# Will this change to a Trainium2 kernel pass its check?

The kernel runs 3 model parts in a row (qformer, siglip, santa) on the 8 cores of one Trainium2 chip. It is written with Tile and Bass and kept as a source tree under src/, which a build step joins into one file. The check builds it, runs it in the instruction-level simulator with the race detector on, and compares the outputs with a reference. The source before the change passes.

## The change

~~~diff
--- a/src/common/attend.py
+++ b/src/common/attend.py
@@ -88,9 +88,9 @@
         self.diag, self.pT = put("a_diag", [128, 4, 128], BF), put("a_pT", [128, 24, 128], BF)
         self.maxes, self.recip = put("a_maxes", [128, 8], F32), put("a_recip", [128, 512], F32)
         self.tensors = [self.diag, self.pT, self.maxes, self.recip]
-    def meet(self, s, *more):
-        s.dve.meet(self.diag, self.maxes, self.recip, *more)
-        s.act.meet(self.pT)
+    def meet(self, s, rings, *more):
+        s.dve.meet(self.diag, self.maxes, self.recip, *rings.rows, *rings.outputs, *more)
+        s.act.meet(self.pT, self.recip, *rings.shifted, *rings.sums)
     def views(self, units, tiles):
         weights = self.pT[:, 0 : units * tiles, :].rearrange("p (u t) q -> p u t q", t=tiles)
         return self.diag, weights, self.maxes, self.recip
--- a/src/common/exchange.py
+++ b/src/common/exchange.py
@@ -16,7 +16,9 @@
         self.c.wait_inc(self.sem[name], inc, acquire=[got[:]])
     def gather(self, name, got, given):
         self._send(name, got, given, repeat="R p f -> S p R f")
-    def gather_rows(self, name, got, given):
+    def gather_rows(self, name, got, given, behind):
+        gpsimd = self.k.nc.gpsimd
+        gpsimd.keepalive_nop([gpsimd.lower_ap(behind[:])])
         self._send(name, got, given, repeat="R p f -> S (R p) f")
     def scatter(self, name, got, given):
         self._send(name, got, given, rearrange="R p S f -> S p R f")
--- a/src/common/norm.py
+++ b/src/common/norm.py
@@ -7,10 +7,10 @@
     def __init__(self, put):
         self.cen, self.out, self.sq = put("n_cen", [128, 288], F32), put("n_out", [128, 288], F32), put("n_sq", [128, 288], BF)
         self.near, self.rstd = put("n_near", [128, 288], BF), put("n_rstd", [128, 32], F32)
-    def meet(self, s, *more):
-        s.dve.meet(self.near, self.cen, self.sq, *more)
-        s.act.meet(self.rstd)
-        s.pool.meet(self.out)
+    def meet(self, s, bank, *more):
+        s.dve.meet(self.near, self.cen, self.sq, self.out, self.rstd, bank, *more)
+        s.act.meet(self.rstd, bank + 1)
+        s.pool.meet(self.out, self.cen)
 def total(k, ps, xb, r):
     def make(view):
         out = r[:] if view is None else view
--- a/src/common/setup.py
+++ b/src/common/setup.py
@@ -15,25 +15,21 @@
         s.hand(k.warm.source, b)
         nc.vector.wait_ge(k.eye_sem, 16)
         s.dve.did(nc.vector.tensor_copy(c.ident[:], c.id32[:]))
-    act.preload_act_table_set("natural_log_exp_and_others")
     with Section(k, "setup") as s:
-        for view, source in qformer_load.first_vectors(k, k.stack):
+        k.act_pid = act.partition_id()
+        for view, source in qformer_load.own_vectors(k, p, k.stack, half):
             act.dma_start(out=view, in_=source).then_inc(k.setup_sem, 16)
+        s.counted(k.setup_sem, 16 * len(k.stack.parts), k.stack.raw)
+        act.preload_act_table_set("natural_log_exp_and_others")
         k.pid = sp.partition_id()
-        parts = qformer_load.own_vectors(k, p, k.stack, half)
-        weights = qformer_load.own_weights(k, p)
-        for i, (t, view, source) in enumerate(weights):
-            if i == 2:
-                for v, x in parts:
-                    sp.dma_start(out=v, in_=x).then_inc(k.setup_sem, 16)
-            sp.dma_start(out=view, in_=source).then_inc(k.w_sems[i], 16)
-            s.counted(k.w_sems[i], 16, t)
-        s.counted(k.setup_sem, 16 * len(k.stack.parts), k.stack.raw)
+        for sem, (t, view, source) in zip(k.w_sems, qformer_load.own_weights(k, p)):
+            sp.dma_start(out=view, in_=source).then_inc(sem, 16)
+            s.counted(sem, 16, t)
         c.fill(k, s)
         heads.zeros(k, s, p)
         s.pool.settle()
         s.pool.did(nc.gpsimd.memset(k.stack3.raw[:], 0.0))
-        qformer_load.later_vectors(k, p, k.stack2)
+    qformer_load.later_vectors(k, p, k.stack2)
 def more_vectors(k, name, queue, sem, stack, extra=()):
     parts = [*stack.parts, *[x for _, *xs in extra for x in xs]]
     with Section(k, name) as s:
--- a/src/qformer/inputs.py
+++ b/src/qformer/inputs.py
@@ -11,9 +11,9 @@
         s.dve.wait(a)
         marks.append(s.dve.did(nc.vector.tensor_copy(xT[:, :, slots, tokens], ps.rearrange("p j (c i) -> p j c i", c=slots.stop - slots.start))))
     return marks
-def turn_own(k, s, p, bank):
+def turn_own(k, s, p, bank, vectors):
     ps, ins = turn_blocks(k, [p.x_own[:, 128 * j : 128 * j + 128] for j in range(6)], bank, 32)
     a = s.pe.did(ins)
-    s.dve.wait(a)
+    s.dve.wait(a, vectors)
     return s.dve.did(k.nc.vector.tensor_tensor(p.xb[:], ps, k.wide("q_b_o", 32), ALU.add))
 
--- a/src/qformer/layer.py
+++ b/src/qformer/layer.py
@@ -22,49 +22,46 @@
     k.x.scatter("mix0", p.mix_got[0][:], p.mix_give[:])
 def first_out(k, p):
     with Section(k, "q_out0") as s:
-        k.norm.meet(s, p.r, p.x_give, p.xb, p.memT)
+        k.norm.meet(s, 1, 0, p.r, p.x_give, p.xb, p.memT)
         s.pe.meet(p.w_o, 0, 1, 2)
-        own = inputs.turn_own(k, s, p, 3)
         a = memory.turn(k, s, p)
+        b = k.stack2.turn(k, s, 4)
+        own = inputs.turn_own(k, s, p, 3, b)
+        s.pool.wait(b)
         s.pe.wait(a)
         keys = lambda b, *tiles: memory.keys(k, s, p, b, tiles)
+        keys(0, 0, 1)
+        a = keys(0, 2, 3)
+        memory.keys_out(k, s, p, 0, a)
         ps, a = project(k, s, lambda c: p.w_o[:, c, :], lambda c: p.mix_got[0][:, c, :], 8, 6, 0)
         marks = []
-        def rest(s):
-            marks.append(keys(0, 2, 3))
-            memory.keys_out(k, s, p, 0, marks[-1])
-            marks.append(keys(1, 0, 1, 2, 3))
-        fill = [lambda s: keys(0, 0), lambda s: keys(0, 1), rest]
-        residual.close(k, s, p, ps, (a, own), ("q_g_a", "q_b_a", None), fill)
+        fill = [lambda s: keys(1, 0), lambda s: keys(1, 1), lambda s: marks.append(keys(1, 2, 3))]
+        residual.close(k, s, p, ps, (a, own), ("q_g_a", "q_b_a", "q_b_co"), fill)
         memory.keys_out(k, s, p, 1, marks[-1])
     k.x.gather("x0", p.x_all[0][:], p.x_give[:].rearrange("p j t -> p (j t)"))
     k.x.scatter("k", p.kT[:], p.k_give[:])
 def cross_queries(k, p):
     with Section(k, "q_cross_q") as s:
         s.pe.meet(p.w_cq, *MEMORY)
-        a = k.stack2.turn(k, s, 4)
-        s.dve.wait(a)
-        s.dve.did(k.nc.vector.tensor_tensor(p.xb[:], p.xb[:], k.wide("q_b_co", 32), ALU.add))
-        s.pool.wait(a)
         a = heads.mask_bias(k, s, p, "q_b_cq", 1)
         s.act.wait(a)
         memory.values(k, s, p, 0)
+        memory.values(k, s, p, 1)
         cross_attention.queries(k, s, p)
-        memory.values(k, s, p, 1)
     k.x.scatter("v", p.v[:], p.v_give[:])
 def cross_half(k, p):
     with Section(k, "q_cross") as s:
-        k.attn.meet(s, p.mix_give)
+        k.attn.meet(s, CROSS, p.mix_give)
         s.pe.meet(p.kT, *CROSS.banks())
         cross_attention.run(k, s, p)
+        warm(k, 12)
     k.x.scatter("mix1", p.mix_got[1][:], p.mix_give[:])
 def second_out(k, p):
     with Section(k, "q_out1") as s:
-        k.norm.meet(s, p.r, p.x_give, p.xb)
+        k.norm.meet(s, 1, 0, p.r, p.x_give, p.xb)
         s.pe.meet(p.w_co, 0, 1, 2)
-        warm(k, 8)
         ps, a = project(k, s, lambda c: p.w_co[:, c, :], lambda c: p.mix_got[1][:, c, :], 8, 6, 0)
-        fill = [lambda s: warm(k, 2), lambda s: warm(k, 3), lambda s: warm(k, 14)]
+        fill = [lambda s: warm(k, 2), lambda s: warm(k, 3), lambda s: warm(k, 21)]
         residual.close(k, s, p, ps, (a,), ("q_g_c", "q_b_c", "q_b_down"), fill)
         k.nc.scalar.preload_act_table_set("gelu_apprx_tanh_and_others")
     k.x.gather("x1", p.x_all[1][:], p.x_give[:].rearrange("p j t -> p (j t)"))
@@ -72,17 +69,18 @@
     with Section(k, "q_ffn") as s:
         beside(s)
         s.pe.meet(p.w_up, p.w_down, *range(7))
-        s.act.meet(p.hid, p.y_give)
-        s.dve.meet(p.y_give)
+        s.act.meet(p.hid, p.y_give, 0, 1, 2, 3, 5)
+        s.dve.meet(p.y_give, 4, 6)
         marks = up(k, s, p.w_up, lambda j: blocks_of(p.x_all[1], 32, j), 6, BLOCKS, lambda m: k.col("q_b_up", m), p.hid, (0, 1, 2))
         marks = down(k, s, p.w_down, p.hid, marks, 6, BLOCKS, p.y_give, (3, 4, 5))
         s.hand(p.y_give, *marks)
         k.nc.scalar.preload_act_table_set("natural_log_exp_and_others")
         k.stack3.turn(k, s, 6)
-        warm(k, 12)
+        warm(k, 16)
     k.x.scatter("y", p.y_got[:], p.y_give[:])
 def close(k, s, p):
-    k.norm.meet(s, p.r, p.y0T)
+    k.norm.meet(s, 1, 0, 3, 4, p.r, p.xb, p.y0T)
+    s.act.meet(4)
     s.pe.meet(*range(5))
     ps = k.arena.bank(0)[:, 0:192]
     a = s.pe.did(fold(k.nc, k.consts.ident, ps, p.y_got))
--- a/src/qformer/load.py
+++ b/src/qformer/load.py
@@ -3,16 +3,12 @@
     return bass.ds(pid // 2 * 192 + pid % 2 * 64, 128)
 def blocks(k, name):
     return k.ins["qformer_" + name].rearrange("(j p) c -> p j c", p=128)
-def first_vectors(k, stack):
-    for n in ("b_o", "g_a", "b_a"):
-        stack.add("q_" + n, k.ins["qformer_" + n][:], 6)
-    return list(stack.parts)
 def own_vectors(k, p, stack, half):
-    own, n = own_columns(k.pid), len(stack.parts)
+    own = own_columns(k.act_pid)
     for name in ("b_k", "b_q"):
         stack.add("q_" + name, k.ins["qformer_" + name][own], 1)
-    stack.add("mask", half[k.pid, :], 1)
-    return stack.parts[n:]
+    stack.add("mask", half[k.act_pid, :], 1)
+    return stack.parts
 def own_weights(k, p):
     own = own_columns(k.pid)
     parts = [(t, t[:], blocks(k, n)[:, :, own]) for n, t in (("w_k", p.w_k), ("w_q", p.w_q), ("w_v", p.w_v))]
@@ -20,7 +16,7 @@
 def later_vectors(k, p, stack):
     i = k.ins
     stack.add("q_b_cq", i["qformer_b_cq"][own_columns(k.pid)], 1)
-    for n in ("b_co", "g_c", "b_c", "b_down", "g_m", "b_m"):
+    for n in ("b_o", "g_a", "b_a", "b_co", "g_c", "b_c", "b_down", "g_m", "b_m"):
         stack.add("q_" + n, i["qformer_" + n][:], 6)
     stack.add("q_b_up", i["qformer_b_up"][:], 3)
 def memory_rows(k, p, st):
@@ -30,19 +26,19 @@
     return [(t[:], k.ins["qformer_x"][lo:hi, :]) for t, (lo, hi) in zip(p.x_nat, ((0, 96), (96, 176), (176, 256)))]
 def first(k, p, st):
     x = k.ins["qformer_x"]
-    st.load(p.x_own, (p.x_own[0:12, :], x[bass.ds(k.pid * 12, 12), :]), (p.x_own[12:32, :], x[bass.ds(k.pid * 20 + 96, 20), :]))
     st.load(p.mem_nat, (p.mem_nat[:], k.ins["qformer_mem"][:, :]))
     memory_rows(k, p, st)
+    for half, t in enumerate(p.w_ck):
+        st.load(t, (t[:], blocks(k, "w_ck")[:, :, 384 * half : 384 * half + 384]))
+    st.load(p.x_own, (p.x_own[0:12, :], x[bass.ds(k.pid * 12, 12), :]), (p.x_own[12:32, :], x[bass.ds(k.pid * 20 + 96, 20), :]))
     out_weights(k, "w_o", p.w_o, st)
 def out_weights(k, name, t, st):
     src = k.ins["qformer_" + name].rearrange("(j r) c -> r j c", r=192)
     st.load(t, *[(t[:, e::2, :], src[64 * e : 64 * e + 128, :, :]) for e in range(2)])
-def memory(k, p, st):
-    for name, pair in (("w_ck", p.w_ck), ("w_cv", p.w_cv)):
-        for half, t in enumerate(pair):
-            st.load(t, (t[:], blocks(k, name)[:, :, 384 * half : 384 * half + 384]))
-        if name == "w_ck":
-            st.load(p.w_cq, (p.w_cq[:], blocks(k, "w_cq")[:, :, own_columns(k.pid)]))
+def cross(k, p, st):
+    st.load(p.w_cq, (p.w_cq[:], blocks(k, "w_cq")[:, :, own_columns(k.pid)]))
+    for half, t in enumerate(p.w_cv):
+        st.load(t, (t[:], blocks(k, "w_cv")[:, :, 384 * half : 384 * half + 384]))
 def late(k, p, st):
     out_weights(k, "w_co", p.w_co, st)
     st.load(p.w_up, (p.w_up[:], blocks(k, "w_up")))
--- a/src/santa/layer.py
+++ b/src/santa/layer.py
@@ -1,4 +1,5 @@
 from src.common.lines import Section
+from src.common.warm import warm
 from src.santa import attention, keys, projections
 def turn_keys(k, p):
     with Section(k, "t_keys") as s:
@@ -11,20 +12,23 @@
         s.counted(dma, 16 * 12, p.v_nat, p.v_new)
     with Section(k, "t_queries") as s:
         s.pe.meet(p.w_q, 4, 5)
-        s.dve.meet(p.q_give)
-        s.act.meet(p.q_give)
+        s.dve.meet(p.q_give, 4)
+        s.act.meet(p.q_give, 5)
         projections.queries(k, s, p)
+        warm(k, 8)
     k.x.scatter("t_q", p.q_got[:, 0:8, :], p.q_give[:])
     with Section(k, "t_attention") as s:
-        s.dve.meet(k.attn.maxes, k.attn.recip, p.diag, p.mix_give)
-        s.act.meet(p.pT)
+        s.dve.meet(k.attn.maxes, k.attn.recip, p.diag, p.mix_give, 0, 1, 2, 6)
+        s.act.meet(p.pT, k.attn.recip, 3, 4, 5)
         s.pe.meet(p.kT, *range(7))
         attention.run(k, s, p)
+        warm(k, 14)
     k.x.gather("t_mix", p.mix_all[:], p.mix_give[:])
 def out_half(k, p):
     nc, ones, ident = k.nc, k.consts.ones, k.consts.ident
     with Section(k, "t_out") as s:
-        s.dve.meet(p.y)
+        s.dve.meet(p.y, 0)
+        s.pe.meet(p.w_o, 0)
         ps = k.arena.bank(0)[0:96, 0:256]
         nc.tensor.matmul(ps, lhsT=ones[0:1, 0:96], rhs=p.rows[:, 128:384], start=True, stop=False)
         res = p.res_got[:].rearrange("p c (b i) -> p (c b) i", i=2)
--- a/src/schedule.py
+++ b/src/schedule.py
@@ -41,7 +41,7 @@
         self.eye_sem, self.setup_sem, self.v_row_sem = (tc.alloc_semaphore(n) for n in ("eye", "setup", "v_row"))
         self.vector_sems = [tc.alloc_semaphore(f"vectors{i}") for i in range(2)]
         self.consts, self.norm, self.attn = Consts(self, put), Norm(put), Scratch(put)
-        self.stack, self.stack2, self.stack3 = Stack(put, "stack", 21), Stack(put, "stack2", 40), Stack(put, "stack3", 100)
+        self.stack, self.stack2, self.stack3 = Stack(put, "stack", 3), Stack(put, "stack2", 58), Stack(put, "stack3", 100)
         columns = Columns(self.stack, self.stack2, self.stack3)
         self.col, self.wide = columns.col, columns.wide
         self.stream, self.warm = Stream(self), Warm(put, BF)
@@ -56,14 +56,14 @@
         siglip_residual.enter(k, sec, s, p.y0T, a)
     k.x.gather("s_x0", s.x_all[0][:], siglip.flat(s.x_give))
     natural(k, "y0_rows", p.y0T, p.y0, 6, (3,))
-    k.x.gather_rows("y0", k.y0_all[:, :], p.y0[:])
+    k.x.gather_rows("y0", k.y0_all[:, :], p.y0[:], behind=s.x_all[0])
 def last(k, s, t):
     with Section(k, "s_end") as sec:
         santa_residual.enter(k, sec, t, s.y1T, siglip.close(k, sec, s))
     k.x.gather("t_h", t.h_all[:], siglip.flat(t.h_give))
     k.x.scatter("t_res", t.res_got[:], t.res_give[:].rearrange("p (s f) -> p s f", s=8))
     natural(k, "y1_rows", s.y1T, s.y1, 9, (4, 5))
-    k.x.gather_rows("y1", k.y1_all[:, :], s.y1[:])
+    k.x.gather_rows("y1", k.y1_all[:, :], s.y1[:], behind=t.h_all)
 def run(tc, ins, outs):
     k = State(tc, ins, outs)
     m, st = k.memory, k.stream
@@ -72,9 +72,9 @@
         k.x = Exchanges(k, NAMES, [*p.shared(), *s.shared(), *t.shared(), k.y0_all, k.y1_all])
         setup(k, p)
         qformer_load.first(k, p, st)
-        qformer_load.memory(k, p, st)
+        more_vectors(k, "vectors2", k.nc.sync, k.vector_sems[0], k.stack2)
+        qformer_load.cross(k, p, st)
         qformer.self_half(k, p)
-        more_vectors(k, "vectors2", k.nc.sync, k.vector_sems[0], k.stack2)
         siglip_load.out_rest(k, st)
         qformer.first_out(k, p)
         st.after(p.x_all[0])
--- a/src/siglip/layer.py
+++ b/src/siglip/layer.py
@@ -13,15 +13,15 @@
     return t[:].rearrange("p j t -> p (j t)")
 def attention(k, p):
     with Section(k, "s_attention") as s:
-        k.attn.meet(s, p.mix_give, p.qk)
-        s.act.meet(p.qk, p.v)
+        k.attn.meet(s, ATTEND, p.mix_give, p.ext_give, p.qk)
+        s.act.meet(p.qk, p.v, 5)
         s.pe.meet(p.w_qkv, *range(7))
         heads.run(k, s, p)
-        warm(k, 10)
+        warm(k, 14)
     k.x.scatter_heads("s_mix", p.mix_got, p.mix_give, p.ext_give)
 def out(k, p):
     with Section(k, "s_out") as s:
-        k.norm.meet(s, p.r, p.x_give, p.xb)
+        k.norm.meet(s, 1, 0, p.r, p.x_give, p.xb)
         s.pe.meet(*p.w_o, 0, 1, 2)
         ps, a = project(k, s, lambda c: p.w_o[c // 4][:, c % 4, :] if c < 8 else p.w_o[1][:, 4, :], lambda c: p.mix_got[:, c, :], 9, 9, 0)
         residual.middle(k, s, p, ps, a)
@@ -32,16 +32,16 @@
 def ffn(k, p):
     with Section(k, "s_ffn") as s:
         s.pe.meet(p.w_up, p.w_down, *range(7))
-        s.act.meet(p.hid, p.y_give)
-        s.dve.meet(p.y_give)
+        s.act.meet(p.hid, p.y_give, 0, 1, 2, 3, 5)
+        s.dve.meet(p.y_give, 4, 6)
         marks = up(k, s, p.w_up, lambda j: blocks_of(p.x_all[1], 32, j), 9, FF_BLOCKS, lambda m: bias(k, m), p.hid, (0, 1, 2))
         marks = down(k, s, p.w_down, p.hid, marks, 9, FF_BLOCKS, p.y_give, (3, 4, 5, 6))
         s.hand(p.y_give, *marks)
         k.nc.scalar.preload_act_table_set("natural_log_exp_and_others")
-        warm(k, 12)
+        warm(k, 16)
     k.x.scatter("s_y", p.y_got[:], p.y_give[:])
 def close(k, s, p):
-    k.norm.meet(s, p.y1T)
+    k.norm.meet(s, 1, 0, p.y1T, p.xb)
     s.pe.meet(0, 1, 2)
     ps = k.arena.bank(0)[:, 0:288]
     a = s.pe.did(fold(k.nc, k.consts.ident, ps, p.y_got))
~~~

## Review

The diff moves the stack2 turn into q_out0 and moves later_vectors out of the setup Section, and it changes which queue fills k.stack. This look asks where each stack, vectors semaphore, setup_sem and w_sems is filled, waited on and turned across src/.

~~~text
$ grep -rnE 'stack[23]?\b|setup_sem|w_sems|vector_sems|more_vectors|act_pid|k\.pid\b|own_vectors|later_vectors|first_vectors' src
src/schedule.py:8:from src.common.setup import more_vectors, setup
src/schedule.py:41:        self.eye_sem, self.setup_sem, self.v_row_sem = (tc.alloc_semaphore(n) for n in ("eye", "setup", "v_row"))
src/schedule.py:42:        self.vector_sems = [tc.alloc_semaphore(f"vectors{i}") for i in range(2)]
src/schedule.py:44:        self.stack, self.stack2, self.stack3 = Stack(put, "stack", 21), Stack(put, "stack2", 40), Stack(put, "stack3", 100)
src/schedule.py:45:        columns = Columns(self.stack, self.stack2, self.stack3)
src/schedule.py:49:        self.w_sems = [tc.alloc_semaphore(f"w{i}") for i in range(4)]
src/schedule.py:77:        more_vectors(k, "vectors2", k.nc.sync, k.vector_sems[0], k.stack2)
src/schedule.py:89:        extra = [*siglip_load.vectors(k, k.stack3), *santa_load.vectors(k, t, k.stack3)]
src/schedule.py:90:        more_vectors(k, "vectors3", k.nc.sync, k.vector_sems[1], k.stack3, extra)
src/common/setup.py:20:        for view, source in qformer_load.first_vectors(k, k.stack):
src/common/setup.py:21:            act.dma_start(out=view, in_=source).then_inc(k.setup_sem, 16)
src/common/setup.py:22:        k.pid = sp.partition_id()
src/common/setup.py:23:        parts = qformer_load.own_vectors(k, p, k.stack, half)
src/common/setup.py:28:                    sp.dma_start(out=v, in_=x).then_inc(k.setup_sem, 16)
src/common/setup.py:29:            sp.dma_start(out=view, in_=source).then_inc(k.w_sems[i], 16)
src/common/setup.py:30:            s.counted(k.w_sems[i], 16, t)
src/common/setup.py:31:        s.counted(k.setup_sem, 16 * len(k.stack.parts), k.stack.raw)
src/common/setup.py:35:        s.pool.did(nc.gpsimd.memset(k.stack3.raw[:], 0.0))
src/common/setup.py:36:        qformer_load.later_vectors(k, p, k.stack2)
src/common/setup.py:37:def more_vectors(k, name, queue, sem, stack, extra=()):
src/common/setup.py:38:    parts = [*stack.parts, *[x for _, *xs in extra for x in xs]]
src/common/setup.py:42:        s.counted(sem, 16 * len(parts), stack.raw, *[t for t, *_ in extra])
src/qformer/layer.py:15:        a = k.stack.turn(k, s, 6)
src/qformer/layer.py:45:        a = k.stack2.turn(k, s, 4)
src/qformer/layer.py:81:        k.stack3.turn(k, s, 6)
src/qformer/load.py:6:def first_vectors(k, stack):
src/qformer/load.py:8:        stack.add("q_" + n, k.ins["qformer_" + n][:], 6)
src/qformer/load.py:9:    return list(stack.parts)
src/qformer/load.py:10:def own_vectors(k, p, stack, half):
src/qformer/load.py:11:    own, n = own_columns(k.pid), len(stack.parts)
src/qformer/load.py:13:        stack.add("q_" + name, k.ins["qformer_" + name][own], 1)
src/qformer/load.py:14:    stack.add("mask", half[k.pid, :], 1)
src/qformer/load.py:15:    return stack.parts[n:]
src/qformer/load.py:17:    own = own_columns(k.pid)
src/qformer/load.py:20:def later_vectors(k, p, stack):
src/qformer/load.py:22:    stack.add("q_b_cq", i["qformer_b_cq"][own_columns(k.pid)], 1)
src/qformer/load.py:24:        stack.add("q_" + n, i["qformer_" + n][:], 6)
src/qformer/load.py:25:    stack.add("q_b_up", i["qformer_b_up"][:], 3)
src/qformer/load.py:33:    st.load(p.x_own, (p.x_own[0:12, :], x[bass.ds(k.pid * 12, 12), :]), (p.x_own[12:32, :], x[bass.ds(k.pid * 20 + 96, 20), :]))
src/qformer/load.py:45:            st.load(p.w_cq, (p.w_cq[:], blocks(k, "w_cq")[:, :, own_columns(k.pid)]))
(51 lines in all)
~~~

The grep showed the turns of stack, stack2 and stack3 at src/qformer/layer.py:15, 45 and 81, and stack filled only through lines 20-31 of src/common/setup.py. This read asks what the sections around those turns meet, wait on and use, in the file that the diff changes most.

~~~text
$ cat -n src/qformer/layer.py | sed -n '1,80p'
1	from concourse import mybir
2	from src.common.ffn import down, up
3	from src.common.lines import Section
4	from src.common.matmul import blocks_of, fold
5	from src.common.out_proj import project
6	from src.common.warm import warm
7	from src.qformer import cross_attention, heads, inputs, memory, residual, self_attention
8	from src.qformer.plan import CROSS, MEMORY, SELF
9	ALU = mybir.AluOpType
10	BLOCKS = (128, 128, 128)
11	def self_half(k, p):
12	    with Section(k, "q_self") as s:
13	        warm(k, 5)
14	        marks = inputs.turn_x(k, s, p)
15	        a = k.stack.turn(k, s, 6)
16	        for line in (s.act, s.dve, s.pool):
17	            line.wait(a)
18	        b = heads.mask_bias(k, s, p, "q_b_q", 0)
19	        s.act.wait(b)
20	        self_attention.run(k, s, p, self_attention.project(k, s, p, marks))
21	        warm(k, 4)
22	    k.x.scatter("mix0", p.mix_got[0][:], p.mix_give[:])
23	def first_out(k, p):
24	    with Section(k, "q_out0") as s:
25	        k.norm.meet(s, p.r, p.x_give, p.xb, p.memT)
26	        s.pe.meet(p.w_o, 0, 1, 2)
27	        own = inputs.turn_own(k, s, p, 3)
28	        a = memory.turn(k, s, p)
29	        s.pe.wait(a)
30	        keys = lambda b, *tiles: memory.keys(k, s, p, b, tiles)
31	        ps, a = project(k, s, lambda c: p.w_o[:, c, :], lambda c: p.mix_got[0][:, c, :], 8, 6, 0)
32	        marks = []
33	        def rest(s):
34	            marks.append(keys(0, 2, 3))
35	            memory.keys_out(k, s, p, 0, marks[-1])
36	            marks.append(keys(1, 0, 1, 2, 3))
37	        fill = [lambda s: keys(0, 0), lambda s: keys(0, 1), rest]
38	        residual.close(k, s, p, ps, (a, own), ("q_g_a", "q_b_a", None), fill)
39	        memory.keys_out(k, s, p, 1, marks[-1])
40	    k.x.gather("x0", p.x_all[0][:], p.x_give[:].rearrange("p j t -> p (j t)"))
41	    k.x.scatter("k", p.kT[:], p.k_give[:])
42	def cross_queries(k, p):
43	    with Section(k, "q_cross_q") as s:
44	        s.pe.meet(p.w_cq, *MEMORY)
45	        a = k.stack2.turn(k, s, 4)
46	        s.dve.wait(a)
47	        s.dve.did(k.nc.vector.tensor_tensor(p.xb[:], p.xb[:], k.wide("q_b_co", 32), ALU.add))
48	        s.pool.wait(a)
49	        a = heads.mask_bias(k, s, p, "q_b_cq", 1)
50	        s.act.wait(a)
51	        memory.values(k, s, p, 0)
52	        cross_attention.queries(k, s, p)
53	        memory.values(k, s, p, 1)
54	    k.x.scatter("v", p.v[:], p.v_give[:])
55	def cross_half(k, p):
56	    with Section(k, "q_cross") as s:
57	        k.attn.meet(s, p.mix_give)
58	        s.pe.meet(p.kT, *CROSS.banks())
59	        cross_attention.run(k, s, p)
60	    k.x.scatter("mix1", p.mix_got[1][:], p.mix_give[:])
61	def second_out(k, p):
62	    with Section(k, "q_out1") as s:
63	        k.norm.meet(s, p.r, p.x_give, p.xb)
64	        s.pe.meet(p.w_co, 0, 1, 2)
65	        warm(k, 8)
66	        ps, a = project(k, s, lambda c: p.w_co[:, c, :], lambda c: p.mix_got[1][:, c, :], 8, 6, 0)
67	        fill = [lambda s: warm(k, 2), lambda s: warm(k, 3), lambda s: warm(k, 14)]
68	        residual.close(k, s, p, ps, (a,), ("q_g_c", "q_b_c", "q_b_down"), fill)
69	        k.nc.scalar.preload_act_table_set("gelu_apprx_tanh_and_others")
70	    k.x.gather("x1", p.x_all[1][:], p.x_give[:].rearrange("p j t -> p (j t)"))
71	def ffn(k, p, beside):
72	    with Section(k, "q_ffn") as s:
73	        beside(s)
74	        s.pe.meet(p.w_up, p.w_down, *range(7))
75	        s.act.meet(p.hid, p.y_give)
76	        s.dve.meet(p.y_give)
77	        marks = up(k, s, p.w_up, lambda j: blocks_of(p.x_all[1], 32, j), 6, BLOCKS, lambda m: k.col("q_b_up", m), p.hid, (0, 1, 2))
78	        marks = down(k, s, p.w_down, p.hid, marks, 6, BLOCKS, p.y_give, (3, 4, 5))
79	        s.hand(p.y_give, *marks)
80	        k.nc.scalar.preload_act_table_set("natural_log_exp_and_others")
~~~

The lines of src/qformer/layer.py show that q_out0 meets banks 0, 1 and 2 on PE and that q_cross_q had turned stack2 into bank 4 after meeting MEMORY. This read of the Section imported at line 3 asks what meet, wait, hand and counted really do for tiles and for bank numbers.

~~~text
$ cat -n src/common/lines.py | sed -n '1,75p'
1	import re
2	class Line:
3	    def __init__(self, engine, sem, psum):
4	        self.engine, self.sem, self.psum, self.n = engine, sem, psum, 0
5	    def did(self, ins):
6	        ins.then_inc(self.sem, 1)
7	        self.n += 1
8	        return self, self.n
9	    def wait(self, *marks):
10	        for line, n in marks:
11	            self.engine.wait_ge(line.sem, n)
12	    def meet(self, *tensors):
13	        tensors = [self.psum[t] if isinstance(t, int) else t for t in tensors]
14	        self.engine.clobber_nop([self.engine.lower_ap(t[:]) for t in tensors])
15	    def settle(self):
16	        if self.n:
17	            self.engine.wait_ge(self.sem, self.n)
18	class Section:
19	    def __init__(self, k, name):
20	        self.k, self.name, self.done, self.handed = k, name, {}, set()
21	        nc, psum = k.nc, k.arena.psum
22	        engines = {"pe": nc.tensor, "act": nc.scalar, "dve": nc.vector, "pool": nc.gpsimd}
23	        self.pe, self.act, self.dve, self.pool = (Line(e, k.sems[n], psum) for n, e in engines.items())
24	        self.lines = self.pe, self.act, self.dve, self.pool
25	    def hand(self, tensor, *marks):
26	        tensor = self.k.arena.psum[tensor] if isinstance(tensor, int) else tensor
27	        for line, n in marks:
28	            self.done.setdefault((line.sem, n), []).append(tensor[:])
29	        self.handed.add(tensor.name)
30	    def counted(self, sem, total, *tensors):
31	        self.done[(sem, total)] = [t[:] for t in tensors]
32	        self.handed.update(t.name for t in tensors)
33	    def __enter__(self):
34	        self.guard = self.k.tc.tile_critical(name=self.name, done=self.done)
35	        self.guard.__enter__()
36	        return self
37	    def __exit__(self, kind, value, trace):
38	        if kind is None:
39	            tensors = self.k.arena.tensors
40	            for line in self.lines:
41	                if not line.n:
42	                    continue
43	                body = " ".join(str(i) for i in self.k.nc.cur_bb.bb.instructions if str(i.engine) == str(line.engine.engine))
44	                named = dict.fromkeys(re.findall(r"sym_ap\(([^)]*)\)", body))
45	                rest = [tensors[n][:] for n in named if n in tensors and n not in self.handed]
46	                self.done.setdefault((line.sem, line.n), []).extend(rest)
47	        return self.guard.__exit__(kind, value, trace)
~~~

The previous grep gave the calls to turn and add on the stacks, not their bodies. This look asks where Stack and Columns are defined, where the sections and meets stand, and which banks the MEMORY, SELF and CROSS plans name, since the diff moves the turn of stack2 into bank 4 ahead of the keys.

~~~text
$ grep -rnE 'class |def (turn|add|col|wide|keys|values|keys_out|close|mask_bias|warm|banks)\b|\.meet\(|MEMORY|CROSS|SELF|ATTEND|arena\.bank\(|Section\(' src
src/schedule.py:25:class Memory:
src/schedule.py:34:class State:
src/schedule.py:54:    with Section(k, "q_end") as sec:
src/schedule.py:61:    with Section(k, "s_end") as sec:
src/common/turn.py:5:    ps = k.arena.bank(bank, BF)[:, 0 : n * rows].rearrange("p (j r) -> p j r", r=rows)
src/common/turn.py:12:    ps = k.arena.bank(bank, BF)[0:cols, 0 : 128 * n]
src/common/norm.py:6:class Norm:
src/common/norm.py:11:        s.dve.meet(self.near, self.cen, self.sq, *more)
src/common/norm.py:12:        s.act.meet(self.rstd)
src/common/norm.py:13:        s.pool.meet(self.out)
src/common/norm.py:27:    mean, var = (k.arena.bank(b)[:, 0:width] for b in (bank, bank + 1))
src/common/warm.py:2:class Warm:
src/common/warm.py:5:def warm(k, n):
src/common/warm.py:7:        k.nc.tensor.matmul(k.arena.bank(BANK), lhsT=k.consts.ones[:], rhs=k.warm.source[:], start=True, stop=True)
src/common/arena.py:6:class Arena:
src/common/arena.py:31:class Region:
src/common/rows_out.py:4:    with Section(k, name) as s:
src/common/lines.py:2:class Line:
src/common/lines.py:18:class Section:
src/common/stream.py:7:class Stream:
src/common/setup.py:7:    with Section(k, "tokens") as s:
src/common/setup.py:19:    with Section(k, "setup") as s:
src/common/setup.py:39:    with Section(k, name) as s:
src/common/consts.py:4:class Consts:
src/common/vectors.py:3:class Stack:
src/common/vectors.py:8:    def add(self, name, src, rows, width=128, start=0, spread=None):
src/common/vectors.py:18:    def turn(self, k, s, bank):
src/common/vectors.py:19:        ps = k.arena.bank(bank, BF)[:, 0 : self.rows]
src/common/vectors.py:23:class Columns:
src/common/vectors.py:28:    def col(self, name, i=0, parts=128, start=0):
src/common/vectors.py:31:    def wide(self, name, width, lo=0, hi=None):
src/common/ffn.py:8:        ps = k.arena.bank(banks[m % len(banks)])[0:n, 0:256]
src/common/ffn.py:21:        ps = k.arena.bank(banks[i % len(banks)])[:, 0 : 256 * n]
src/common/out_proj.py:5:    ps = k.arena.bank(bank)[:, 0 : nb * 32].rearrange("p (j t) -> p j t", t=32)
src/common/exchange.py:2:class Exchanges:
src/common/exchange.py:23:    def close(self):
src/common/attend.py:6:class Rings:
src/common/attend.py:9:    def banks(self):
src/common/attend.py:26:            ps = k.arena.bank(rings.rows[i % len(rings.rows)])[:, 0 : 128 * each]
src/common/attend.py:43:            ps = k.arena.bank(rings.shifted[i % len(rings.shifted)])[:, 0 : 128 * each]
(135 lines in all)
~~~

The read showed that meet issues a clobber_nop on the given engine, that wait is a bare semaphore wait and that Section runs inside tile_critical; the grep was cut off before the plans and memory code. The wait at src/qformer/layer.py:29 takes the mark that memory.turn returns, a count that takes in the earlier mark of turn_own at line 27 as well. Which banks do turn, keys and keys_out use, and in what order?

~~~text
$ cat -n src/qformer/memory.py | sed -n '1,60p'
1	from src.common.matmul import chain
2	from src.common.turn import turn_blocks
3	from src.qformer.plan import MEMORY
4	def starts(c):
5	    return c // 2 * 192 + c % 2 * 64
6	def turn(k, s, p):
7	    for bank, (lo, hi) in zip(MEMORY, ((0, 8), (8, 11))):
8	        ps, ins = turn_blocks(k, [p.mem_nat[:, 128 * j : 128 * j + 128] for j in range(lo, hi)], bank, 128)
9	        a = s.pe.did(ins)
10	        s.dve.wait(a)
11	        a = s.dve.did(k.nc.vector.tensor_copy(p.memT[:, lo:hi, :], ps))
12	    return a
13	def keys(k, s, p, b, tiles):
14	    nc, ps = k.nc, k.arena.bank(MEMORY[b])
15	    for t in tiles:
16	        at, here = starts(4 * b + t), ps[:, 128 * t : 128 * t + 128]
17	        w, col = p.w_ck[at // 384], at % 384
18	        chain(nc, here, [(w[:, j, col : col + 128], p.memT[:, j, :]) for j in range(11)], stop=False)
19	        ins = nc.tensor.matmul(here, lhsT=p.rows[:, at : 128 + at], rhs=k.consts.ones[0:1, :], start=False, stop=True)
20	    return s.pe.did(ins)
21	def keys_out(k, s, p, b, ready):
22	    s.act.wait(ready)
23	    ps = k.arena.bank(MEMORY[b])
24	    a = s.act.did(k.nc.scalar.copy(p.k_give[:, 4 * b : 4 * b + 4, :], ps.rearrange("p (s r) -> p s r", r=128)))
25	    s.hand(MEMORY[b], a)
26	def values(k, s, p, b):
27	    nc = k.nc
28	    ps = k.arena.bank(MEMORY[b])[:, 0:384]
29	    chain(nc, ps, [(p.memT[:, j, :], p.w_cv[b][:, j, :]) for j in range(11)], stop=False)
30	    a = s.pe.did(nc.tensor.matmul(ps, lhsT=k.consts.ones[0:1, :], rhs=p.rows[:, 768 + 384 * b : 1152 + 384 * b], start=False, stop=True))
31	    give = p.v_give[:].rearrange("p (j e) c -> p j e c", e=2)
32	    s.act.wait(a)
33	    for e in range(2):
34	        s.act.did(nc.scalar.copy(give[:, 2 * b : 2 * b + 2, e, :], ps.rearrange("p (j c) -> p j c", c=192)[:, :, 64 * e : 64 * e + 128]))
~~~

The read showed that turn and keys both use MEMORY[0] and MEMORY[1], and that turn's last mark is a DVE copy. Whether these banks collide with bank 3 of turn_own, bank 4 of stack2's turn, the norm banks or the queries decides the hazard: which numbers do the plans hold?

~~~text
$ grep -rnE '^(MEMORY|CROSS|SELF|ATTEND|BANK|FF_BLOCKS)|Rings\(|bank\(|banks|psum|k\.norm|meet\(self|turn_own|mask_bias|queries\(' src/qformer
src/qformer/self_attention.py:11:    kps, qps = a.bank(3)[:, 0:256], a.bank(4)[:, 0:256]
src/qformer/self_attention.py:12:    vps = a.bank(5)[:, 0:256].rearrange("p (t c) -> p t c", c=128)
src/qformer/self_attention.py:18:    units = heads.queries(k, s, p, qps, m, "q_b_q", 0)
src/qformer/layer.py:18:        b = heads.mask_bias(k, s, p, "q_b_q", 0)
src/qformer/layer.py:25:        k.norm.meet(s, p.r, p.x_give, p.xb, p.memT)
src/qformer/layer.py:27:        own = inputs.turn_own(k, s, p, 3)
src/qformer/layer.py:42:def cross_queries(k, p):
src/qformer/layer.py:49:        a = heads.mask_bias(k, s, p, "q_b_cq", 1)
src/qformer/layer.py:52:        cross_attention.queries(k, s, p)
src/qformer/layer.py:58:        s.pe.meet(p.kT, *CROSS.banks())
src/qformer/layer.py:63:        k.norm.meet(s, p.r, p.x_give, p.xb)
src/qformer/layer.py:85:    k.norm.meet(s, p.r, p.y0T)
src/qformer/layer.py:87:    ps = k.arena.bank(0)[:, 0:192]
src/qformer/inputs.py:14:def turn_own(k, s, p, bank):
src/qformer/plan.py:3:SELF = Rings(rows=(0, 1), shifted=(2, 3), sums=(5,), outputs=(4,))
src/qformer/plan.py:4:CROSS = Rings(rows=(0, 1), shifted=(2, 3), sums=(5,), outputs=(4, 6))
src/qformer/plan.py:5:MEMORY = (6, 5)
src/qformer/memory.py:14:    nc, ps = k.nc, k.arena.bank(MEMORY[b])
src/qformer/memory.py:23:    ps = k.arena.bank(MEMORY[b])
src/qformer/memory.py:28:    ps = k.arena.bank(MEMORY[b])[:, 0:384]
src/qformer/heads.py:4:def queries(k, s, p, ps, ready, name, which):
src/qformer/heads.py:19:def mask_bias(k, s, p, name, which):
src/qformer/cross_attention.py:6:def queries(k, s, p):
src/qformer/cross_attention.py:7:    ps = k.arena.bank(3)[:, 0:256]
src/qformer/cross_attention.py:9:    heads.queries(k, s, p, ps, a, "q_b_cq", 1)
~~~

The plan gives MEMORY as (6, 5), and src/qformer/cross_attention.py:7 puts the cross queries in bank 3, so keys in 6 and 5 share no bank with turn_own in 3 or stack2's turn in 4. The diff reorders st.load calls of the Stream named at src/schedule.py:47 in its context; what queue, semaphore and count does each load use?

~~~text
$ cat -n src/common/stream.py | sed -n '1,45p'
1	SLOTS = 8
2	RUN = 768
3	def chunks(n, run=RUN):
4	    parts = -(-n // run)
5	    cuts = [n * i // parts for i in range(parts + 1)]
6	    return [slice(a, b) for a, b in zip(cuts, cuts[1:])]
7	class Stream:
8	    def __init__(self, k):
9	        self.k, self.turn, self.gate = k, 0, None
10	        self.ring = [k.tc.alloc_semaphore(f"ring{i}") for i in range(SLOTS)]
11	    def load(self, tensor, *parts, reads=(), run=RUN):
12	        sem, nc = self.ring[self.turn % SLOTS], self.k.nc
13	        self.turn += 1
14	        gate, self.gate = self.gate, None
15	        tensors = [t[:] for t in (tensor, gate, *reads) if t is not None]
16	        pieces = [(v[..., c], x[..., c]) for v, x in parts for c in chunks(v.shape[-1], run)]
17	        with self.k.tc.tile_critical(name=f"load{self.turn}", done={(sem, 16 * len(pieces)): tensors}):
18	            if gate is not None:
19	                nc.sync.keepalive_nop([nc.sync.lower_ap(gate[:])])
20	            for view, source in pieces:
21	                nc.sync.dma_start(out=view, in_=source).then_inc(sem, 16)
22	    def after(self, buffer):
23	        self.gate = buffer
~~~

Each load takes the next of 8 ring semaphores with a completion count of 16 per piece, and starts with a keepalive_nop on SP where after() has set a gate; the diff moves the loads of x_own, mem_nat, the memory rows, w_ck and w_o among those slots, while w_cq and w_cv keep theirs. What do the pages say tile_critical does with a reused semaphore, with a nop inside it, and with waits at its entry?

~~~text
$ grep -rnE 'tile_critical|clobber_nop|keepalive_nop' docs
(library or docs, not printed)
~~~

The grep pointed to the page on Tile, docs/trainium-docs/programming-models/02-tile.md, lines 118 to 180, for critical sections. This read asks there when each engine waits for the tensors of a section with done, what a nop in the body changes, and how a semaphore may serve several sections.

~~~text
$ cat -n docs/trainium-docs/programming-models/02-tile.md | sed -n '116,190p'
(library or docs, not printed)
~~~

For a section with done=, the page says that Tile holds a body instruction back for prior work on the tensors it uses, takes counts relative to where the section begins, and keeps increments of a listed semaphore behind the count of the section before; ordering inside one body, also within one engine, is left to the kernel. Stack2's columns are now made and read in one body: which engines read them, and who else calls the changed meets?

~~~text
$ grep -rnE 'wide\(|k\.col\(|norm\.meet|attn\.meet|ATTEND|^BANK|def (finish|close|middle|enter|total|normal|shift|apply|scale)|norm\.[a-z]+\(' src
src/common/norm.py:14:def total(k, ps, xb, r):
src/common/warm.py:1:BANK = 7
src/common/vectors.py:31:    def wide(self, name, width, lo=0, hi=None):
src/common/exchange.py:23:    def close(self):
src/qformer/self_attention.py:16:    keys = act.did(nc.scalar.activation(p.kT_self[:], kps, ACT.Identity, bias=k.col("q_b_k")))
src/qformer/layer.py:25:        k.norm.meet(s, p.r, p.x_give, p.xb, p.memT)
src/qformer/layer.py:47:        s.dve.did(k.nc.vector.tensor_tensor(p.xb[:], p.xb[:], k.wide("q_b_co", 32), ALU.add))
src/qformer/layer.py:57:        k.attn.meet(s, p.mix_give)
src/qformer/layer.py:63:        k.norm.meet(s, p.r, p.x_give, p.xb)
src/qformer/layer.py:77:        marks = up(k, s, p.w_up, lambda j: blocks_of(p.x_all[1], 32, j), 6, BLOCKS, lambda m: k.col("q_b_up", m), p.hid, (0, 1, 2))
src/qformer/layer.py:84:def close(k, s, p):
src/qformer/layer.py:85:    k.norm.meet(s, p.r, p.y0T)
src/qformer/inputs.py:18:    return s.dve.did(k.nc.vector.tensor_tensor(p.xb[:], ps, k.wide("q_b_o", 32), ALU.add))
src/qformer/heads.py:5:    nc, act, dve, col, m = k.nc, s.act, s.dve, k.col, k.col("mask")
src/qformer/heads.py:21:    return s.pool.did(k.nc.gpsimd.tensor_tensor(p.masked_bias[:, which : which + 1], k.col(name), k.col("mask"), ALU.mult))
src/qformer/heads.py:24:def finish(k, s, p):
src/qformer/heads.py:25:    nc, dve, m = k.nc, s.dve, k.col("mask")
src/qformer/residual.py:4:def close(k, s, p, ps, ready, names, fill=(), end=False):
src/qformer/residual.py:7:    out, mark = layer_norm(k, s, total(k, ps, p.xb, p.r), ready, 6, 0, 32, 1e-5, lambda lo, hi: wide(gain, 32, lo, hi), 1, fill)
src/qformer/residual.py:10:        return dve.did(nc.vector.tensor_tensor(p.y0T[:], out, wide(bias, 32), ALU.add))
src/qformer/residual.py:11:    a = dve.did(nc.vector.tensor_tensor(p.x_give[:], out, wide(bias, 32), ALU.add))
src/qformer/residual.py:13:    dve.did(nc.vector.tensor_tensor(p.xb[:], out, wide(bias, 32), ALU.add))
src/qformer/residual.py:16:        dve.did(nc.vector.tensor_tensor(p.xb[:], p.xb[:], wide(following, 32), ALU.add))
src/santa/projections.py:10:    s.dve.did(nc.vector.tensor_scalar(p.kT[:, :, 320], ps, k.col("t_b_k"), None, ALU.add))
src/santa/projections.py:26:        bias = k.col("t_b_q", h)
src/santa/residual.py:4:def enter(k, s, p, y1T, tokens):
src/santa/residual.py:7:    out, a = layer_norm(k, s, y1T[:, :, 0:12], [first], 9, 7, 12, 1e-5, lambda lo, hi: wide("t_g_a", 12, lo, hi), 1, [lambda s: tokens(12, 32)])
src/santa/residual.py:9:    a = s.dve.did(nc.vector.tensor_tensor(p.h_give[:], out, wide("t_b_a", 12), ALU.add))
src/siglip/layer.py:10:from src.siglip.plan import ATTEND
src/siglip/layer.py:16:        k.attn.meet(s, p.mix_give, p.qk)
src/siglip/layer.py:24:        k.norm.meet(s, p.r, p.x_give, p.xb)
src/siglip/layer.py:31:    return k.col("s_b_up", m) if m < 4 else k.col("s_b_up4", parts=26)
src/siglip/layer.py:43:def close(k, s, p):
src/siglip/layer.py:44:    k.norm.meet(s, p.y1T)
src/siglip/plan.py:3:ATTEND = Rings(rows=(0, 1), shifted=(2, 3), sums=(5,), outputs=(6, 4))
src/siglip/attention.py:6:from src.siglip.plan import ATTEND
src/siglip/attention.py:15:        bias = k.col("s_pack", i, parts=108)
src/siglip/attention.py:43:    def finish(u, o, r, marks):
src/siglip/attention.py:50:    a = attend(k, s, units, 2, (groups, values), SCALE, ATTEND, k.attn.views(4, 2), finish, fill)
src/siglip/residual.py:5:def enter(k, s, p, y0T, ready):
(47 lines in all)
~~~

The grep showed every norm.meet and attn.meet caller is changed by the diff, that turn_own adds q_b_o on DVE, and that residual.close passes the gain to layer_norm with bank 1. Which engine reads that gain and xb in src/common/norm.py, and does the pool or DVE wait on stack2's turn cover it?

~~~text
$ cat -n src/common/norm.py | sed -n '1,62p'
1	from concourse import mybir
2	from src.common.arena import BF, F32
3	from src.common.matmul import chain
4	ALU = mybir.AluOpType
5	ACT = mybir.ActivationFunctionType
6	class Norm:
7	    def __init__(self, put):
8	        self.cen, self.out, self.sq = put("n_cen", [128, 288], F32), put("n_out", [128, 288], F32), put("n_sq", [128, 288], BF)
9	        self.near, self.rstd = put("n_near", [128, 288], BF), put("n_rstd", [128, 32], F32)
10	    def meet(self, s, *more):
11	        s.dve.meet(self.near, self.cen, self.sq, *more)
12	        s.act.meet(self.rstd)
13	        s.pool.meet(self.out)
14	def total(k, ps, xb, r):
15	    def make(view):
16	        out = r[:] if view is None else view
17	        ins = k.nc.vector.tensor_tensor(out, ps, xb[:], ALU.add)
18	        return (out, ins) if view is None else ins
19	    return make
20	def layer_norm(k, s, x, ready, own, twice, width, eps, gain, bank, fill=()):
21	    nc, norm, ones = k.nc, k.norm, k.consts.ones
22	    pe, act, dve, pool = s.pe, s.act, s.dve, s.pool
23	    n = own + twice
24	    view = lambda t, m: t[:, 0 : m * width].rearrange("p (j t) -> p j t", t=width)
25	    over = lambda ap, m: ap.unsqueeze(1).broadcast_to([128, m, width])
26	    cen, sq, out, rstd = view(norm.cen, own), view(norm.sq, own), view(norm.out, n), norm.rstd[:, 0:width]
27	    mean, var = (k.arena.bank(b)[:, 0:width] for b in (bank, bank + 1))
28	    fill, near = list(fill), x
29	    if callable(x):
30	        near, total = view(norm.near, own), x
31	        dve.wait(*ready)
32	        pe.wait(dve.did(total(near)))
33	        x, a = total(None)
34	        dve.wait(dve.did(a))
35	    else:
36	        pe.wait(*ready)
37	    if fill:
38	        fill.pop(0)(s)
39	    a = pe.did(chain(nc, mean, [(ones[:], near[:, j, :]) for j in [*range(own), *range(twice)]]))
40	    dve.wait(a)
41	    centered = dve.did(nc.vector.scalar_tensor_tensor(cen, over(mean, own), -1.0 / (128 * n), x, ALU.mult, ALU.add))
42	    pool.wait(centered)
43	    g = pool.did(nc.gpsimd.tensor_tensor(out[:, 0:own, :], cen, gain(0, own), ALU.mult))
44	    if twice:
45	        pool.settle()
46	        g = pool.did(nc.gpsimd.tensor_tensor(out[:, own:n, :], cen[:, 0:twice, :], gain(own, n), ALU.mult))
47	    dve.settle()
48	    a = dve.did(nc.vector.tensor_tensor(sq, cen, cen, ALU.mult))
49	    if fill:
50	        fill.pop(0)(s)
51	    pe.wait(a)
52	    a = pe.did(chain(nc, var, [(ones[:], sq[:, j, :]) for j in [*range(own), *range(twice)]]))
53	    act.wait(a)
54	    a = act.did(nc.scalar.activation(rstd, var, ACT.Ln, scale=1.0 / (128 * n), bias=k.consts.eps(eps)))
55	    act.wait(a)
56	    a = act.did(nc.scalar.activation(rstd, rstd, ACT.Exp, scale=-0.5))
57	    if fill:
58	        fill.pop(0)(s)
59	    dve.wait(a, g)
60	    return out, dve.did(nc.vector.tensor_tensor(out, out, over(rstd, n), ALU.mult))
~~~

Layer_norm reads the gain on Pool at line 43 of src/common/norm.py and xb on DVE at line 17. The pool wait at the diff's q_out0 covers Pool only if the mark of turn follows the column write; what does Stack.turn in src/common/vectors.py wait for, write and return, and how does Stack size its rows?

~~~text
$ cat -n src/common/vectors.py | sed -n '1,40p'
1	from src.common.arena import BF, F32
2	from src.common.lines import Section
3	class Stack:
4	    def __init__(self, put, name, rows, dtype=BF):
5	        self.rows, self.used, self.at, self.parts = rows, 0, {}, []
6	        self.raw = put(name + "_raw", [rows, 128], dtype)
7	        self.cols = put(name + "_cols", [128, rows], F32)
8	    def add(self, name, src, rows, width=128, start=0, spread=None):
9	        if name not in self.at:
10	            n = 4 if spread else rows
11	            self.at[name] = (self.used, n)
12	            self.used += n
13	        first, step = spread or (0, 1)
14	        r0 = self.at[name][0] + first
15	        assert self.used <= self.rows, name
16	        out = self.raw[r0 : r0 + step * (rows - 1) + 1 : step, start : start + width]
17	        self.parts.append((out, src.rearrange("(r w) -> r w", w=width)))
18	    def turn(self, k, s, bank):
19	        ps = k.arena.bank(bank, BF)[:, 0 : self.rows]
20	        a = s.pe.did(k.nc.tensor.transpose(ps, self.raw[:], k.consts.ident[0 : self.rows, 0 : self.rows]))
21	        s.dve.wait(a)
22	        return s.dve.did(k.nc.vector.tensor_copy(self.cols[:], ps))
23	class Columns:
24	    def __init__(self, *stacks):
25	        self.stacks = stacks
26	    def find(self, name):
27	        return next((st.cols, *st.at[name]) for st in self.stacks if name in st.at)
28	    def col(self, name, i=0, parts=128, start=0):
29	        cols, c, _ = self.find(name)
30	        return cols[start : start + parts, c + i : c + i + 1]
31	    def wide(self, name, width, lo=0, hi=None):
32	        cols, c, rows = self.find(name)
33	        hi = rows if hi is None else hi
34	        return cols[:, c + lo : c + hi].unsqueeze(2).broadcast_to([128, hi - lo, width])
~~~

The read showed that turn has PE transpose raw, DVE wait for that and copy the columns, and that its returned mark is that DVE copy; the row sums fit exactly. The Pool and DVE waits therefore cover the column readers that were read. Left open are the bodies of Exchanges, Arena placement and santa attention. Does the check on the changed kernel agree with a pass?

## Verdict

1. The change moves three vectors (q_b_o, q_g_a, q_b_a) into stack2, turns it in q_out0, loads w_ck earlier, and adds meets, warm matmuls and a Pool nop.
2. Column reads weigh most: q_b_o, q_g_a, q_b_a are now written and read in one body, and Tile does not make one instruction of a body wait for another of the same body (02-tile.md:118). Earlier, q_self made them. Stack.turn returns its DVE copy's mark (vectors.py:22); DVE waits for it in turn_own, Pool by pool.wait(b) before the gain at norm.py:43. Covered. By 02-tile.md:153, an access after the section that depends on what the body did with a tensor listed in done= is made to wait for the listed value.
3. Banks: MEMORY is (6, 5), turn_own uses 3, stack2 uses 4, norm 1 and 2, the projection 0. memory.turn's last DVE mark still precedes keys through pe.wait(a). No overlap.
4. xb: own is in ready, waited on at norm.py:31. The q_b_co addition takes the branch at residual.py:16 already used for q_b_down.
5. Capacity: 1+1+1 = 3 and 1+9*6+3 = 58 satisfy vectors.py:15; columns total 3+58 = 21+40.
6. Counts: setup_sem expects 16 per part; increments of a reused ring semaphore, which done= lists, are held until the section before has its full count (02-tile.md:157).
7. Meets repeat names across engines, as q_ffn did for y_give; each names a write of its tensors on its engine (02-tile.md:170).
8. Open: the Exchanges body behind keepalive_nop, which likely waits after its own send and so forms no cycle; Arena placement; bank 7's other users. Weighed as low risk: passes.

Forecast: passes.

## The check

~~~text
tile_stack_qformer_siglip_santa.py: 42 modules, 1375 lines
Relative error of output 0 in the simulator: 3.465e-03
Relative error of output 1 in the simulator: 4.517e-03
Relative error of output 2 in the simulator: 5.242e-03
1 passed
~~~

## What the pass rests on

The check passed, so the forecast held, but a pass does not show why. At src/qformer/inputs.py DVE waits for its own earlier mark of stack2's turn. Does src/qformer/residual.py, where xb is written and then updated on DVE, also wait between two dependent DVE instructions?

~~~text
$ cat -n src/qformer/residual.py | sed -n '1,18p'
1	from concourse import mybir
2	from src.common.norm import layer_norm, total
3	ALU = mybir.AluOpType
4	def close(k, s, p, ps, ready, names, fill=(), end=False):
5	    nc, dve, wide = k.nc, s.dve, k.wide
6	    gain, bias, following = names
7	    out, mark = layer_norm(k, s, total(k, ps, p.xb, p.r), ready, 6, 0, 32, 1e-5, lambda lo, hi: wide(gain, 32, lo, hi), 1, fill)
8	    dve.wait(mark)
9	    if end:
10	        return dve.did(nc.vector.tensor_tensor(p.y0T[:], out, wide(bias, 32), ALU.add))
11	    a = dve.did(nc.vector.tensor_tensor(p.x_give[:], out, wide(bias, 32), ALU.add))
12	    s.hand(p.x_give, a)
13	    dve.did(nc.vector.tensor_tensor(p.xb[:], out, wide(bias, 32), ALU.add))
14	    if following:
15	        dve.settle()
16	        dve.did(nc.vector.tensor_tensor(p.xb[:], p.xb[:], wide(following, 32), ALU.add))
17	    return a
~~~

The read showed dve.settle at line 15 of src/qformer/residual.py between two dependent DVE instructions on xb, so the kernel does wait within one engine there. What does the check report when turn_own no longer waits for the mark of stack2's turn?

The vectors mark in turn_own is the wait that orders the DVE add, which reads q_b_o from stack2's columns, behind the DVE copy that writes those columns in the same section. Tile does not make one instruction of a body wait for another of the same body, and the remaining wait on the PE transposes of x_own says nothing of the DVE copy. Without the mark no wait in turn_own holds the DVE read behind that copy, so the race detector should likely report a data race on the stack2 columns.

~~~diff
--- a/src/qformer/inputs.py
+++ b/src/qformer/inputs.py
@@ -14,6 +14,6 @@
 def turn_own(k, s, p, bank, vectors):
     ps, ins = turn_blocks(k, [p.x_own[:, 128 * j : 128 * j + 128] for j in range(6)], bank, 32)
     a = s.pe.did(ins)
-    s.dve.wait(a, vectors)
+    s.dve.wait(a)
     return s.dve.did(k.nc.vector.tensor_tensor(p.xb[:], ps, k.wide("q_b_o", 32), ALU.add))
 
~~~

The run ends with a RaceCondition from the race detector on stack2_cols, between the DVE tensor_copy in src/common/vectors.py and the DVE tensor_tensor in turn_own of src/qformer/inputs.py.

~~~text
tile_stack_qformer_siglip_santa.py: 42 modules, 1375 lines
E   concourse.bass_interp.WorkerRaceCondition: Worker process crashed during simulation: 1 (exit code 1), 2 (exit code 1), 3 (exit code 1), 4 (exit code 1), 5 (exit code 1), 6 (exit code 1), 7 (exit code 1), 8 (exit code 1)
E   Worker 1 raised bass_rust.RaceCondition: Single-core race (core 0)
E   READ(timed_kernel/stack2_cols_110) without proper synchronization with prior op WRITE(timed_kernel/stack2_cols_110) which is DVE instruction #22, but this READ is only synchronized with DVE instructions through #19.
E   Prior Instruction I-506 : DVE TensorCopy wait:S[line_pe]>=23 out=[dt.float32@timed_kernel/stack2_cols_110_set:[[58, 128], [1, 58]]] in=[dt.bfloat16@bank4_set:[[1024, 128], [1, 58]]]  update:S[line_dve]++1 layer=timed_kernel
E   Current Instruction I-514 : DVE TensorTensor wait:S[line_pe]>=24 out=[dt.float32@timed_kernel/xb_148_set:[[192, 128], [1, 192]]] in=[dt.bfloat16@bank3_set:[[1024, 128], [1, 192]], dt.float32@timed_kernel/stack2_cols_110_set+1:[[58, 128], [1, 6], [0, 32]]] op=AluOpType.add  update:S[line_dve]++1 layer=timed_kernel
E   Prior WRITE AP: PhysicalAccessPattern(ap=[[58, 128], [1, 58]], offset=0, dtype=dt.float32, dynamic_ap_info=None, memref='timed_kernel/stack2_cols_110', memsetref='timed_kernel/stack2_cols_110_set', shape_register=None, bass_ap=None)
E   Current READ AP: PhysicalAccessPattern(ap=[[58, 128], [1, 6], [0, 32]], offset=1, dtype=dt.float32, dynamic_ap_info=None, memref='timed_kernel/stack2_cols_110', memsetref='timed_kernel/stack2_cols_110_set', shape_register=None, bass_ap=None)
E   Shadow view of prior WRITE:243
E   Shadow view of current READ:252
E   Prior Instruction Traceback:
E     File "test_sim_stack_qformer_siglip_santa.py", line 1161, in test_tile_stack_qformer_siglip_santa
E       _rtest()
E     File "test_sim_stack_qformer_siglip_santa.py", line 867, in test_tile_stack_qformer_siglip_santa
E       _ret = tile_stack_qformer_siglip_santa_kernel(tc, ins, outs)
E     File "src/main.py:13, in tile_stack_qformer_siglip_santa_kernel
E       schedule__run(tc, ins, outs)
E     File "src/schedule.py:79, in schedule__run
E       qformer_layer__first_out(k, p)
E     File "src/qformer/layer.py:28, in qformer_layer__first_out
E       b = k.stack2.turn(k, s, 4)
E     File "src/common/vectors.py:22, in turn
E       return s.dve.did(k.nc.vector.tensor_copy(self.cols[:], ps))
E   Current Instruction Traceback:
E     File "test_sim_stack_qformer_siglip_santa.py", line 1161, in test_tile_stack_qformer_siglip_santa
E       _rtest()
E     File "test_sim_stack_qformer_siglip_santa.py", line 867, in test_tile_stack_qformer_siglip_santa
E       _ret = tile_stack_qformer_siglip_santa_kernel(tc, ins, outs)
E     File "src/main.py:13, in tile_stack_qformer_siglip_santa_kernel
E       schedule__run(tc, ins, outs)
E     File "src/schedule.py:79, in schedule__run
E       qformer_layer__first_out(k, p)
E     File "src/qformer/layer.py:29, in qformer_layer__first_out
E       own = qformer_inputs__turn_own(k, s, p, 3, b)
E     File "src/qformer/inputs.py:18, in qformer_inputs__turn_own
E       return s.dve.did(k.nc.vector.tensor_tensor(p.xb[:], ps, k.wide("q_b_o", 32), qformer_inputs__ALU.add))
E   caused by RuntimeError: in instruction I-514: OpDebugInfo(OpDebugInfoData { op_name: None, tensorizer_id: None, filename: Some("tile_stack_qformer_siglip_santa.py"), lineno: Some(719), bass_funcname: Some("qformer_inputs__turn_own"), kernel_name: Some("test_tile_stack_qformer_siglip_santa:timed_kernel"), 
E   (The other workers' errors are in this exception's `raised`, and on stderr.)
1 failed
~~~

## Why

In the changed q_out0, Stack.turn in src/common/vectors.py has DVE copy the transposed rows into stack2_cols, and turn_own in src/qformer/inputs.py has DVE read q_b_o from those columns. The mark of that copy, passed as vectors, makes DVE wait before the read. With that wait removed, the run ended in a RaceCondition on stack2_cols: the read was synchronized with DVE only through #19, while the copy was #22. With it, the check passed. The runs do not isolate the Pool wait, the bank meets, the load order or the nop in gather_rows.

To carry away: a DVE read of columns that DVE had copied in the same section held behind a wait for the copy's mark, in the old q_cross_q as in the new q_out0, and raced in q_out0 without it.

Read before the verdict: src/qformer/layer.py:1-80, src/common/lines.py:1-75, src/qformer/memory.py:1-60, src/common/stream.py:1-45, docs/trainium-docs/programming-models/02-tile.md:116-190, src/common/norm.py:1-62, src/common/vectors.py:1-40.
